# Will this change to a Trainium2 kernel pass its check?

The kernel runs 3 model parts in a row (falcon, hunyuan, whisper) on the 8 cores of one Trainium2 chip. It is written with Tile and Bass and kept as a source tree under src/, which a build step joins into one file. The check builds it, runs it in the instruction-level simulator with the race detector on, and compares the outputs with a reference. The source before the change passes.

## The change

~~~diff
--- a/src/hunyuan/ffn.py
+++ b/src/hunyuan/ffn.py
@@ -41,7 +41,7 @@
             env.nc.vector.tensor_tensor(t, ps, self.gate[0:n, c], ALU.mult)
             env.nc.vector.tensor_tensor(self.y[:, c], t, self.x[0:n, c], ALU.add)
         gens = [sums.run(self.pieces, m0, count, slice(0, n), close, banks, sum_banks, stream, early) for m0, count in chunks]
-        return gens[0] if len(gens) == 1 else ffn.lagged(gens, len(recv_at))
+        return gens[0] if len(gens) == 1 else ffn.lagged(gens, len(recv_at) - 1)
 ALL_CHUNKS = ((0, D // 128),)
 assert NEXT + MORE == 96 and CHUNKS
 
--- a/src/hunyuan/stages.py
+++ b/src/hunyuan/stages.py
@@ -189,17 +189,17 @@
         part.y = self.y_next = env.tile("h_y_next", [NEXT, D], BF, self.map.hand.start)
         self.y_more = env.tile("h_y_more", [MORE, D], BF, self.xb_at)
         self.more = Part(env, "h_more", MORE, self.x_more, self.gates[1], self.y_more)
-        with self.more.opened(self.map.more.again()) as send:
-            send(self.more_t)
-        env.fill(8.0)
+        env.fill(5.5)
         run(part.up(self.b_up, 1, span, (0, 1, 2)))
         down = part.down(self.late_rows[2], ALL_CHUNKS, span.sub(MH * 4 * NEXT * 8), span, (0, 1, 2), (3, 4, 5), early=True)
         run(until_sent(down))
-        env.fill(6.0)
-        env.filler.add(self.feed_more(self.map.more_hid.again()))
+        env.fill(5.5)
         with env.exchange.open(x) as ex:
             run(down)
             ex.gather(self.y_next[:, 0:x.shape[1]], "R p f -> S (R p) f")
+        with self.more.opened(self.map.more.again()) as send:
+            send(self.more_t)
+        return self.feed_more(self.map.more_hid.again())
     def feed_more(self, span):
         env = self.env
         yield from self.more.up(self.b_up, 2, span, (6, 7), last=True)
--- a/src/sbuf_map.py
+++ b/src/sbuf_map.py
@@ -35,7 +35,7 @@
         self.next = at(p0, 10752, "rows for the next layer")
         self.more = at(p0 + 10752, HALL, "the other rows, gathered")
         self.more_hid = at(self.audio.end, 2560 + 8192, "hidden of the other rows")
-        self.small3 = at(self.keep.start, 8192 + 5760, "third layer's small tiles")
+        self.small3 = at(self.keep.start + 1024, 8192 + 5760, "third layer's small tiles")
         self.rows3 = at(self.mem.start, quarter, "third layer's rows")
         self.temp3 = self.tail
 
--- a/src/schedule.py
+++ b/src/schedule.py
@@ -49,10 +49,9 @@
     hunyuan.norm3()
     x_at = sbuf_map.hand.start + D * 2
     x = env.tile("w_x", [WT, WD], BF, x_at)
-    hunyuan.feed_next(x[:])
-    env.fill(4.0)
+    more = hunyuan.feed_next(x[:])
     def close():
         env.filler.finish()
         hunyuan.store()
-    whisper.run(x, x_at, falcon.store, close)
+    whisper.run(x, x_at, more, falcon.store, close)
 
--- a/src/whisper/stages.py
+++ b/src/whisper/stages.py
@@ -34,7 +34,7 @@
         env.nc.vector.tensor_copy(b_ck[:, 0:2], two["b"])
         env.nc.vector.tensor_copy(b_ck[:, 2:3], one["b"])
         yield from cross_kv.run(env, self.mems, self.b_cv, b_ck[:], self.k_t, self.v, self.mem_at, self.map.frames_t, banks)
-    def run(self, x, y_at, quiet, close):
+    def run(self, x, y_at, more, quiet, close):
         env, ins, nc, cols = self.env, self.env.ins, self.env.nc, self.cols
         keep, span, temp = self.map.small3.again(), self.map.rows3.again(), self.map.temp3
         x1 = env.tile("w_x1", [T, D], F32, keep)
@@ -47,7 +47,8 @@
         h = env.tile("w_h", [128, KD, T], BF, keep)
         nc.gpsimd.memset(v[:], 1.0)
         cross_kv.swap(env, self.k_t, self.v)
-        norm_turn(env, h, x, EPS, cols["g_a"], cols["b_a"], temp.again(), "w_n", (4, 5), 6.0)
+        norm_turn(env, h, x, EPS, cols["g_a"], cols["b_a"], temp.again(), "w_n", (4, 5), 9.0)
+        env.filler.add(more)
         names = ["w_wqkv0", f"w_wqkv{KD // 2}"]
         ps = self_attn.project(env, h, [env.stream.take(n) for n in names], bias, 3, (0, 1, 2))
         env.stream.done(*names)
~~~

## Review

The change moves self.small3 1024 bytes up from self.keep.start in src/sbuf_map.py and defers the calls around self.more in src/hunyuan/stages.py. The first question, from the hunk in src/sbuf_map.py, is which regions lie around keep, small3, more, more_hid and hand, and with what sizes.

~~~text
$ cat -n src/sbuf_map.py | sed -n '1,60p'
1	from src.common.arena import Span
2	from src.falcon.ffn import RECVS, SENDS, SLOT
3	TOTAL = 212736
4	CONST, RING, HAND, KEEP = 2560, 57 * 1024, 5632, 27 * 1024
5	SMALL, ATT = 10 * 1024, 25088
6	HALL = 16896
7	X1 = 8192
8	class SbufMap:
9	    def __init__(self):
10	        span = Span(0, TOTAL, "sbuf")
11	        self.const, self.ring = span.sub(CONST, "constants"), span.sub(RING, "ring")
12	        self.hand = span.sub(HAND, "hand-over")
13	        self.keep = span.sub(KEEP, "kept")
14	        self.work = work = span.sub(span.left, "work")
15	        w, rest = work.start, work.start + SMALL + ATT
16	        assert ATT == HALL + X1
17	        def at(start, size, name):
18	            assert start + size <= work.end, name
19	            return Span(start, size, name)
20	        self.hall = at(w + SMALL, HALL, "h of all tokens")
21	        self.late_x = at(rest, 16384, "x1, xb and rows")
22	        p0 = rest + 16384
23	        quarter = (SENDS + RECVS) * SLOT // 4
24	        self.exps = at(p0, quarter, "P of head 0"), at(p0 + 2 * quarter, quarter, "P of head 1")
25	        self.pads = at(p0 + quarter, quarter, "self attention")
26	        self.mem = at(p0 + 3 * quarter, quarter, "audio frames")
27	        self.qkv = at(p0 + 4 * quarter, 14592, "q, k, v and mix")
28	        self.b_down = at(self.qkv.end, 3072, "row of w_down")
29	        self.tail = at(work.end - 12288, 12288, "rows and first norm")
30	        self.cross = at(p0, 3 * quarter, "cross attention")
31	        assert self.b_down.end <= self.tail.start
32	        self.audio = at(w, SMALL + HALL - 2560, "cross keys and values")
33	        self.audio_w = at(w + SMALL + HALL, 8192, "w_ck"), at(work.end - 8192, 8192, "w_cv")
34	        self.frames_t = self.audio.end, self.qkv.start + 11008
35	        self.next = at(p0, 10752, "rows for the next layer")
36	        self.more = at(p0 + 10752, HALL, "the other rows, gathered")
37	        self.more_hid = at(self.audio.end, 2560 + 8192, "hidden of the other rows")
38	        self.small3 = at(self.keep.start, 8192 + 5760, "third layer's small tiles")
39	        self.rows3 = at(self.mem.start, quarter, "third layer's rows")
40	        self.temp3 = self.tail
~~~

Answered: keep begins at 2560 + 58368 + 5632 = 66560 and runs to 94208 (line 13). The new small3 is 67584 to 81536, more_hid starts at audio.end, and more follows next. The hunk in src/whisper/stages.py uses small3 as keep: which tiles does run put there?

~~~text
$ cat -n src/whisper/stages.py | sed -n '1,80p'
1	from src.common.arena import Span
2	from src.common.norms import norm_turn
3	from src.common.types import BF, F32
4	from src.common.vectors import Columns, row, rows_of
5	from src.whisper import cross, cross_kv, ffn, plan, self_attn, wide
6	from src.whisper.config import D, E, EPS, G, HALF, HEADS, KD, R_TILES, SCALE, T, V_W
7	class Whisper:
8	    def __init__(self, env, sbuf_map):
9	        self.env, self.map = env, sbuf_map
10	    def make_room(self):
11	        env = self.env
12	        self.keep = self.map.audio.again()
13	        self.k_t = env.tile("w_ck_t", [128, 2, HEADS, HALF], BF, self.keep)
14	        self.v = env.tile("w_cv", [128, R_TILES, HEADS, V_W], BF, self.keep)
15	    def fetch_vectors(self):
16	        env, ins, temp = self.env, self.env.ins, Span(self.map.hand.start + 4096, 1536)
17	        vec = [(n, ins[f"whisper_{n}"], 128) for n in ("g_a", "b_a", "g_c", "b_c", "g_m", "b_m")]
18	        cb = ins["whisper_b_ck"]
19	        self.vec = [Columns(env, "w_vec", vec, temp), Columns(env, "w_bck2", [("b", cb[0:256], 128)], temp),
20	                    Columns(env, "w_bck1", [("b", cb[256:G], 64)], temp)]
21	        self.b_cv = row(env, "w_bcv", ins["whisper_b_cv"], temp)
22	    def fetch(self):
23	        for load, span in zip(plan.loads_before(self.env.ins), self.map.audio_w):
24	            self.env.stream.side(load, span.start)
25	        mem = self.map.mem.start
26	        self.mem_at, self.mems = (mem, mem + 2560, mem + 5120), {}
27	        for j in range(3):
28	            cross_kv.fetch(self.env, self.mems, j, self.mem_at)
29	        cross_kv.constant_rows(self.env, self.k_t)
30	    def before(self, banks):
31	        env = self.env
32	        self.cols, two, one = (v.turn(self.keep, banks[0]) for v in self.vec)
33	        b_ck = env.tile("w_bck", [128, 3], F32, self.keep)
34	        env.nc.vector.tensor_copy(b_ck[:, 0:2], two["b"])
35	        env.nc.vector.tensor_copy(b_ck[:, 2:3], one["b"])
36	        yield from cross_kv.run(env, self.mems, self.b_cv, b_ck[:], self.k_t, self.v, self.mem_at, self.map.frames_t, banks)
37	    def run(self, x, y_at, quiet, close):
38	        env, ins, nc, cols = self.env, self.env.ins, self.env.nc, self.cols
39	        keep, span, temp = self.map.small3.again(), self.map.rows3.again(), self.map.temp3
40	        x1 = env.tile("w_x1", [T, D], F32, keep)
41	        b_cq, b_up, b_down = (row(env, f"w_b{n}", ins[f"whisper_b_{n}"], keep) for n in ("cq", "up", "down"))
42	        bias = rows_of(env, "w_bqkv", [ins[f"whisper_b_{n}"] for n in "qkv"], span)
43	        b_o, b_co = (row(env, f"w_b{n}", ins[f"whisper_b_{n}"], span) for n in ("o", "co"))
44	        q_t, k_t = (env.tile(n, [128, HEADS, T], BF, keep) for n in ("w_q", "w_k"))
45	        v = env.tile("w_v", [T, HEADS, V_W], BF, keep)
46	        mix = env.tile("w_mix", [T, HEADS, E], BF, keep)
47	        h = env.tile("w_h", [128, KD, T], BF, keep)
48	        nc.gpsimd.memset(v[:], 1.0)
49	        cross_kv.swap(env, self.k_t, self.v)
50	        norm_turn(env, h, x, EPS, cols["g_a"], cols["b_a"], temp.again(), "w_n", (4, 5), 6.0)
51	        names = ["w_wqkv0", f"w_wqkv{KD // 2}"]
52	        ps = self_attn.project(env, h, [env.stream.take(n) for n in names], bias, 3, (0, 1, 2))
53	        env.stream.done(*names)
54	        t = temp.again()
55	        self_attn.to_rows(env, q_t, ps[0], SCALE, t, 3)
56	        self_attn.to_rows(env, k_t, ps[1], 1.0, t, 4)
57	        env.evac.copy(v[:, :, 0:E], ps[2][:].rearrange("p (h e) -> p h e", h=HEADS))
58	        env.fill(0.5)
59	        self_attn.attend(env, q_t, k_t, v, mix, t, (5, 3, 4))
60	        t = temp.again()
61	        every = wide.gather_mix(env, mix, t, 4)
62	        env.fill(6.0)
63	        wide.project(env, "o", every, b_o, x, x1, t, 0)
64	        norm_turn(env, h, x1[:], EPS, cols["g_c"], cols["b_c"], temp.again(), "w_n", (4, 5), 11.0)
65	        t = temp.again()
66	        q_t = env.tile("w_cq", [128, HEADS, T], BF, t)
67	        nc.gpsimd.memset(q_t[E:128, :, :], 0.0)
68	        ps = self_attn.project(env, h, [env.stream.take("w_wcq")], b_cq, 1, (0,))
69	        env.stream.done("w_wcq")
70	        env.fill(1.0)
71	        self_attn.to_rows(env, q_t, ps[0], SCALE, t, 4)
72	        env.fill(1.0)
73	        quiet()
74	        cross.attend(env, q_t, self.k_t, self.v, mix, t, (0, 2), 4, (0, 1), 5)
75	        t = temp.again()
76	        every = wide.gather_mix(env, mix, t, 4)
77	        env.fill(6.0)
78	        wide.project(env, "co", every, b_co, x1, x1, t, 0)
79	        norm_turn(env, h, x1[:], EPS, cols["g_m"], cols["b_m"], temp.again(), "w_n", (4, 5), 11.0)
80	        close()
~~~

The hunk in src/hunyuan/stages.py moves the more.opened block behind the gather of feed_next and returns the feed_more generator. The question is what stands around it: where the tiles y_next, y_more, more_t and x_more are placed.

~~~text
$ cat -n src/hunyuan/stages.py | sed -n '145,224p'
145	        att.scores(0, 0)
146	        for g in range(HEADS // 4):
147	            if g + 1 < HEADS // 4:
148	                att.scores(g + 1, 2 * ((g + 1) % 2))
149	            env.fill(1.5)
150	            att.sums(g, 4, 5)
151	            upto = (g + 1) * N4 // 128
152	            turn_all(env, mix_t[:, done:upto, :], flat[:, 128 * done:], OWN, 128, upto - done, (4,))
153	            done = upto
154	        def take(n, ps):
155	            at, width = BLOCKS3[n]
156	            c = slice(at, at + width)
157	            nc.vector.tensor_tensor(self.x1[:, c], ps, self.x1[:, c], ALU.add)
158	            nc.vector.bn_stats(self.stats[:, n, :], self.x1[:, c])
159	        names = [f"h_wco{k}" for k in range(KD)]
160	        cross.output(env, mix_t, lambda k: env.stream.take(names[k])[:, 0, :], b_co, names, take, (0, 1, 2))
161	    def norm3(self):
162	        env, nc, span = self.env, self.env.nc, Span(self.map.qkv.start + 8448, 6144)
163	        temp = Span(self.map.cross.start + 12288, 6144)
164	        self.next_t = env.tile("h_next_t", [128, KD, NEXT], BF, span)
165	        self.more_t = env.tile("h_more_t", [128, KD, MORE], BF, span)
166	        self.x_more = env.tile("h_x_more", [MORE, D], F32, self.map.late_x.start + D * 6)
167	        mv, inv = env.tile("h_n3_mv", [OWN, 2], F32, temp), env.tile("h_n3_inv", [OWN, 1], F32, temp)
168	        xn = env.tile("h_n3_xn", [OWN, D], BF, temp)
169	        nc.vector.bn_aggr(mv[:], self.stats[:])
170	        inv_sqrt(env, inv[:], mv[:, 1:2], EPS, temp, "h_n3")
171	        normalize(env, xn[:], self.x1[:], mv[:, 0:1], inv[:])
172	        env.fill(5.0)
173	        parts = [env.bank("h_n3_ps", [128, 6, OWN], BF, b) for b in (4, 5)]
174	        for k in range(KD):
175	            nc.tensor.transpose(parts[k // 6][:, k % 6, :], xn[:, 128 * k:128 * k + 128], env.consts.ident[0:OWN, 0:OWN])
176	        def modulate_part(dst, t0, n):
177	            for k in range(KD):
178	                c = slice(k, k + 1)
179	                env.evac.affine(dst[:, k, :], parts[k // 6][:, k % 6, t0:t0 + n], self.mod[4][:, c], self.mod[3][:, c])
180	        self.part = Part(env, "h_next", NEXT, self.x1, self.gates[1])
181	        with self.part.opened(self.map.next.again()) as send:
182	            modulate_part(self.next_t, 0, NEXT)
183	            send(self.next_t)
184	        modulate_part(self.more_t, NEXT, MORE)
185	        nc.gpsimd.dma_start(out=self.x_more[:], in_=self.x1[NEXT:OWN, :])
186	    def feed_next(self, x):
187	        env, part, span = self.env, self.part, self.map.next.again()
188	        span.take(part.bytes)
189	        part.y = self.y_next = env.tile("h_y_next", [NEXT, D], BF, self.map.hand.start)
190	        self.y_more = env.tile("h_y_more", [MORE, D], BF, self.xb_at)
191	        self.more = Part(env, "h_more", MORE, self.x_more, self.gates[1], self.y_more)
192	        with self.more.opened(self.map.more.again()) as send:
193	            send(self.more_t)
194	        env.fill(8.0)
195	        run(part.up(self.b_up, 1, span, (0, 1, 2)))
196	        down = part.down(self.late_rows[2], ALL_CHUNKS, span.sub(MH * 4 * NEXT * 8), span, (0, 1, 2), (3, 4, 5), early=True)
197	        run(until_sent(down))
198	        env.fill(6.0)
199	        env.filler.add(self.feed_more(self.map.more_hid.again()))
200	        with env.exchange.open(x) as ex:
201	            run(down)
202	            ex.gather(self.y_next[:, 0:x.shape[1]], "R p f -> S (R p) f")
203	    def feed_more(self, span):
204	        env = self.env
205	        yield from self.more.up(self.b_up, 2, span, (6, 7), last=True)
206	        yield from self.more.down(self.late_rows[2], CHUNKS, self.map.next.again(), span, (6, 7), (6, 7), "late")
207	        env.stream.done(*[f"h_wdn{m}" for m in range(0, MH, 2)])
208	        self.every = env.nc.dram_tensor("hunyuan_every", [8, OWN, D], BF, addr_space="Shared")
209	        env.exchange.run([(self.every[:, 0:NEXT, :], self.y_next[:], {"repeat": "R p f -> S R p f"}),
210	                          (self.every[:, NEXT:OWN, :], self.y_more[:], {"repeat": "R p f -> S R p f"})], "late")
211	    def store(self):
212	        for block in BLOCKS[0:2]:
213	            dst, src = rows_in_order(self.every, *block, D)(self.env.outs[1])
214	            self.env.nc.sync.dma_start(out=dst, in_=src)
~~~

The whisper lines gave small3 users: x1, three rows, q_t, k_t, v, mix and h in whisper run lines 40 to 47; feed_more, deferred, still reads b_up, and its part was given gates[1]. They did not show where gates, xb_at and mod lie. From map.keep in src/sbuf_map.py and self.gates in src/hunyuan/stages.py: who places tiles in keep, and from which line?

~~~text
$ grep -rnE 'map\.(keep|small3|late_x|more|more_hid|hand|tail|next|hall|audio|rows3|temp3|mem)\b|self\.(gates|xb_at|mod|b_up|late_rows) ?[,=]|Span\(' src
src/hunyuan/stages.py:18:        keep = sbuf_map.keep.again()
src/hunyuan/stages.py:41:        self.b_up = self.vec[1].turn(self.small, banks[1])["b"]
src/hunyuan/stages.py:49:        raw, self.gates = modulate.fetch(self.env, every, span, temp)
src/hunyuan/stages.py:53:        self.mod = modulate.columns(self.env, *self.mod_at, bank)
src/hunyuan/stages.py:55:        env, ins, temp = self.env, self.env.ins, self.map.tail.again()
src/hunyuan/stages.py:59:        self.h = env.tile("h_hall", [128, KD, T], BF, self.map.hall.start)
src/hunyuan/stages.py:91:        env, nc, att, mix, span = self.env, self.env.nc, self.att, self.mix, self.map.late_x.again()
src/hunyuan/stages.py:92:        self.x1, self.xb_at = env.tile("h_x1", [OWN, D], F32, span), span.take(D * 2)
src/hunyuan/stages.py:95:        self.late_rows = b_cq, b_co, row(env, "h_bdown", env.ins["hunyuan_b_down"], self.map.b_down.again())
src/hunyuan/stages.py:162:        env, nc, span = self.env, self.env.nc, Span(self.map.qkv.start + 8448, 6144)
src/hunyuan/stages.py:163:        temp = Span(self.map.cross.start + 12288, 6144)
src/hunyuan/stages.py:166:        self.x_more = env.tile("h_x_more", [MORE, D], F32, self.map.late_x.start + D * 6)
src/hunyuan/stages.py:181:        with self.part.opened(self.map.next.again()) as send:
src/hunyuan/stages.py:187:        env, part, span = self.env, self.part, self.map.next.again()
src/hunyuan/stages.py:189:        part.y = self.y_next = env.tile("h_y_next", [NEXT, D], BF, self.map.hand.start)
src/hunyuan/stages.py:192:        with self.more.opened(self.map.more.again()) as send:
src/hunyuan/stages.py:195:        run(part.up(self.b_up, 1, span, (0, 1, 2)))
src/hunyuan/stages.py:199:        env.filler.add(self.feed_more(self.map.more_hid.again()))
src/hunyuan/stages.py:205:        yield from self.more.up(self.b_up, 2, span, (6, 7), last=True)
src/hunyuan/stages.py:206:        yield from self.more.down(self.late_rows[2], CHUNKS, self.map.next.again(), span, (6, 7), (6, 7), "late")
src/sbuf_map.py:10:        span = Span(0, TOTAL, "sbuf")
src/sbuf_map.py:19:            return Span(start, size, name)
src/whisper/stages.py:12:        self.keep = self.map.audio.again()
src/whisper/stages.py:16:        env, ins, temp = self.env, self.env.ins, Span(self.map.hand.start + 4096, 1536)
src/whisper/stages.py:25:        mem = self.map.mem.start
src/whisper/stages.py:39:        keep, span, temp = self.map.small3.again(), self.map.rows3.again(), self.map.temp3
src/schedule.py:34:    env.filler.add(hunyuan.before(sbuf_map.hall.again(), (6, 7)))
src/schedule.py:41:    falcon.down_first(sbuf_map.hand.again())
src/schedule.py:50:    x_at = sbuf_map.hand.start + D * 2
src/common/arena.py:16:        return Span(self.take(size), size, name or self.name)
src/common/arena.py:18:        return Span(self.start, self.end - self.start, self.name)
src/common/arena.py:20:        return Span(self.at, self.end - self.at, self.name)
src/falcon/stages.py:84:        before_mix(Span(plan.rest.start + 48 * 1024, plan.rest.end - plan.rest.start - 48 * 1024))
src/falcon/stages.py:120:        mine = Span(self.plan.rest.start + 70912, 4096)
~~~

The call cross_kv.swap in whisper run line 49 now follows feed_next with the more.opened block sent later, and norm_turn follows it. The question is what swap does in src/whisper/cross_kv.py, and which memory it receives into.

~~~text
$ cat -n src/whisper/cross_kv.py | sed -n '1,75p'
1	from src.common.turn import turn_all
2	from src.common.types import BF, F32
3	from src.common.vectors import add_row
4	from src.whisper.config import CHUNKS, D, E, G, HALF, HEADS, KD, R_TILES, V_W
5	def constant_rows(env, k_t):
6	    c, n = env.consts, 2 * HEADS * HALF
7	    flat = k_t[:].rearrange("p s h r -> p (s h r)")
8	    zeros = c.idle[E:128, :].unsqueeze(1).broadcast_to([128 - E, n // 256, 256])
9	    env.stream.load(flat[E:128, :].rearrange("p (a b) -> p a b", b=256), zeros)
10	    ones = c.ones[E:E + 2, :].unsqueeze(1).broadcast_to([2, n // 128, 128])
11	    env.stream.load(flat[E:E + 2, :].rearrange("p (a b) -> p a b", b=128), ones)
12	def fetch(env, mems, j, mem_at):
13	    if j < R_TILES // 2:
14	        mems[j] = env.tile("w_mem", [128, D], BF, mem_at[j % len(mem_at)])
15	        env.stream.load(mems[j][:], env.ins["whisper_mem"][128 * j:128 * j + 128, :])
16	def run(env, mems, b_cv, b_ck, k_t, v, mem_at, mem_t_at, banks):
17	    nc, tiles = env.nc, R_TILES // 2
18	    nc.gpsimd.memset(v[:, :, :, E:V_W], 1.0)
19	    w_ck, w_cv = env.stream.take("w_wck"), env.stream.take("w_wcv")
20	    turned = {}
21	    def turn(j, part):
22	        if j < tiles:
23	            if not part:
24	                turned[j] = env.tile("w_mem_t", [128, KD, 128], BF, mem_t_at[j % 2])
25	            k = slice(5 * part, 5 * part + 5)
26	            turn_all(env, turned[j][:, k, :], mems[j][:, 640 * part:], 128, 128, 5, banks[0:1])
27	            if part:
28	                fetch(env, mems, j + len(mem_at), mem_at)
29	    turn(0, 0)
30	    yield 0.4
31	    turn(0, 1)
32	    yield 0.4
33	    for j in range(tiles):
34	        mem_t, cols = turned[j], slice(128 * j, 128 * j + 128)
35	        ps = env.bank("w_cv_ps", [128, G], F32, banks[1])
36	        add_row(env, ps[:], b_cv[:], 128)
37	        for k in range(KD):
38	            nc.tensor.matmul(ps[:], mem_t[:, k, :], w_cv[:, k, :], start=False, stop=k == KD - 1)
39	        env.evac.copy(v[:, j, :, 0:E], ps[:].rearrange("p (h e) -> p h e", h=HEADS))
40	        yield 2.0
41	        for c, (at, width) in enumerate(CHUNKS):
42	            ps = env.bank("w_ck_ps", [128, 128], F32, banks[c % 2])
43	            for k in range(KD):
44	                nc.tensor.matmul(ps[0:width, :], w_ck[:, k, at:at + width], mem_t[:, k, :], start=k == 0, stop=k == KD - 1)
45	            for i in range(width // E):
46	                p = slice(E * i, E * i + E)
47	                env.evac.affine(k_t[0:E, 0, at // E + i, cols], ps[p, :], 1.0, b_ck[p, c:c + 1])
48	            yield 0.9
49	            if c == 1:
50	                turn(j + 1, 0)
51	                yield 0.4
52	        turn(j + 1, 1)
53	        yield 0.4
54	def swap(env, k_t, v):
55	    half = R_TILES // 2
56	    k, frames = k_t[0:E, :, :, :].rearrange("p s h r -> p s (h r)"), "p j h e -> p (j h e)"
57	    env.exchange.swap_pair([(k[:, 1, :], k[:, 0, :]), (v[:, half:, :, :].rearrange(frames), v[:, 0:half, :, :].rearrange(frames))], "pair")
~~~

The grep placed hunyuan tiles in map.keep from line 18 of src/hunyuan/stages.py; swap ends in env.exchange.swap_pair of k_t and v under the name pair, with no receive memory outside them. The question is which tiles lie in keep from 66560 on, in which order and of which size, and where self.small and mod_at lie.

~~~text
$ cat -n src/hunyuan/stages.py | sed -n '12,90p'
12	                                TILES, V_W)
13	from src.hunyuan.ffn import ALL_CHUNKS, Part
14	from src.hunyuan.self_attn import SelfAttention
15	class Hunyuan:
16	    def __init__(self, env, sbuf_map):
17	        self.env, self.map = env, sbuf_map
18	        keep = sbuf_map.keep.again()
19	        self.small = keep.sub(1024)
20	        self.keep = keep.sub(keep.left)
21	    def fetch(self, temp):
22	        env, ins = self.env, self.env.ins
23	        w_mod, w_ckv = plan.loads_before(ins)
24	        env.stream.side(w_ckv, temp)
25	        self.text = cross_kv.inputs(env, temp)
26	        self.cond = modulate.inputs(env, temp)
27	        self.w_up0 = plan.up_loads(ins)[0]
28	        self.vec = (Columns(env, "h_gain", [(n, ins[f"hunyuan_g_{n}"], E) for n in ("qn", "kn", "cqn", "ckn")], self.small),
29	                    Columns(env, "h_bup", [("b", ins["hunyuan_b_up"], 128)], self.small))
30	        env.stream.side(w_mod, self.keep.start)
31	    def before(self, temp, banks):
32	        env, keep = self.env, self.keep
33	        span = temp.sub(6 * 1024)
34	        temp = temp.sub(temp.left)
35	        self.k_all = env.tile("h_k_all", [128, 8, MINE, MEM], BF, keep)
36	        self.v_all = env.tile("h_v_all", [128, 8, 2, MINE, V_W], BF, keep)
37	        g = self.vec[0].turn(self.small, banks[0])
38	        for n in g:
39	            env.nc.vector.tensor_scalar_mul(g[n], g[n], ROOT * (SCALE if "q" in n else 1.0))
40	        self.gain = {n: v[0:E, :] for n, v in g.items()}
41	        self.b_up = self.vec[1].turn(self.small, banks[1])["b"]
42	        yield 0.1
43	        silu = modulate.condition(env, self.cond[0], span, banks[0])
44	        self.finish_kv = yield from cross_kv.run(env, *self.text, self.gain["ckn"], self.k_all, self.v_all, temp, banks)
45	        every = yield from modulate.compute(env, silu, self.cond[1], span, banks)
46	        self.mod_at = every, keep.sub(keep.left), span
47	    def send_before(self):
48	        every, span, temp = self.mod_at
49	        raw, self.gates = modulate.fetch(self.env, every, span, temp)
50	        self.finish_kv()
51	        self.mod_at = raw, span
52	    def modulation(self, bank):
53	        self.mod = modulate.columns(self.env, *self.mod_at, bank)
54	    def attention_input(self, x):
55	        env, ins, temp = self.env, self.env.ins, self.map.tail.again()
56	        self.x = x
57	        self.rows = rows_of(env, "h_bqkv", [ins[f"hunyuan_b_{n}"] for n in "qkv"], temp), row(env, "h_bo", ins["hunyuan_b_o"], temp)
58	        mine = env.tile("h_ht", [128, KD, OWN], BF, temp)
59	        self.h = env.tile("h_hall", [128, KD, T], BF, self.map.hall.start)
60	        @contextmanager
61	        def opened():
62	            with env.exchange.open(self.h[:].rearrange("p k (r t) -> p k r t", t=OWN)) as ex:
63	                yield lambda: ex.gather(mine[:], "R p k t -> S p k R t")
64	        norm_turn(env, mine, x, EPS, self.mod[1], self.mod[0], temp, "h_n1", (0, 1), 6.0, opened)
65	        env.stream.hold(self.h[:])
66	    def projections(self, between):
67	        env, nc, span = self.env, self.env.nc, self.map.qkv.again()
68	        q, k = (env.tile(n, [128, MINE, T], BF, span) for n in ("h_q", "h_k"))
69	        v = env.tile("h_v", [128, TILES, MINE, V_W], BF, span)
70	        self.mix = env.tile("h_mix", [OWN, 8, MINE, E], BF, span)
71	        nc.gpsimd.memset(q[64:128, :, :], 0.0)
72	        nc.gpsimd.memset(k[64:128, :, :], 0.0)
73	        nc.gpsimd.memset(k[M_ROW:M_ROW + 2, :, :], 1.0)
74	        nc.gpsimd.memset(v[:, :, :, E:V_W], 1.0)
75	        project = qkv.Project(env, self.h, self.rows[0], (self.gain["qn"], self.gain["kn"]), q, k, v, self.map.exps)
76	        ps = project.multiply(0, (0, 1, 2, 3), 4)
77	        for pair in range(qkv.PAIRS):
78	            n = project.norm(pair, ps)
79	            if pair + 1 < qkv.PAIRS:
80	                ps = project.multiply(pair + 1, (0, 1, 2, 3), 4)
81	            else:
82	                env.stream.done("h_wqkv")
83	                env.fill(3.0)
84	            if pair == 0:
85	                between()
86	            else:
87	                env.fill(2.0)
88	            project.turn(pair, n, (5, 6))
89	        self.att = SelfAttention(env, q, k, v, self.map.pads.again(), self.map.exps)
90	    def attention(self, whisper):
~~~

The exchange calls in the printed lines are exchange.open with ex.gather, exchange.run with the name late, and swap_pair. The question is where src/ defines swap_pair and open, and where the filler is defined with fill, add and finish.

~~~text
$ grep -rnE 'def (swap_pair|open|opened|run|fill|add|finish|gather|done|take|until_sent|lagged|sent)\b|"late"|"pair"|^class |^RINGS|D = |NEXT|sub\(' src/common
src/common/owners.py:1:NEXT, MORE, REST = 12, 84, 32
src/common/owners.py:2:OWN2 = NEXT + MORE
src/common/owners.py:3:BLOCKS = ((0, NEXT, 0), (NEXT, MORE, 8 * NEXT), (OWN2, REST, 8 * OWN2))
src/common/arena.py:7:class Span:
src/common/arena.py:10:    def take(self, size):
src/common/arena.py:15:    def sub(self, size, name=None):
src/common/arena.py:24:class Arena:
src/common/stream.py:3:class Load:
src/common/stream.py:21:class Stream:
src/common/stream.py:59:    def take(self, name):
src/common/stream.py:62:    def done(self, *names, last=None):
src/common/order.py:5:def run(gen):
src/common/order.py:17:class Fill:
src/common/order.py:20:    def add(self, gen):
src/common/order.py:22:    def fill(self, us):
src/common/order.py:36:    def finish(self, count=None):
src/common/evac.py:2:class Evac:
src/common/consts.py:3:class Consts:
src/common/vectors.py:2:class Columns:
src/common/env.py:1:class Env:
src/common/env.py:6:    def fill(self, us):
src/common/ffn.py:44:class Sums:
src/common/ffn.py:48:    def run(self, pieces, m0, count, rows, close, banks, sum_banks, stream=None, early=False):
src/common/ffn.py:78:def until_sent(gen):
src/common/ffn.py:83:def lagged(gens, lag, before_last=None):
src/common/exchange.py:5:class Open:
src/common/exchange.py:14:    def gather(self, in_, pattern="R p f -> S p R f"):
src/common/exchange.py:18:class Exchange:
src/common/exchange.py:22:    def open(self, *outs, stream=None):
src/common/exchange.py:25:    def run(self, moves, stream=None):
src/common/exchange.py:28:    def gather(self, out, in_, pattern="R p f -> S p R f", stream=None):
src/common/exchange.py:32:    def swap_pair(self, moves, stream):
src/common/types.py:11:QUAD = ("core_a", "core_b")
src/common/pipeline.py:3:class Pipeline:
src/common/pipeline.py:7:    def run(self, name, count, shape, banks, steps, evacuate, reads, writes):
~~~

Answered: self.small with b_up takes 66560 to 67584 (lines 19, 41), so the new small3 misses it; k_all, v_all and mod data follow. Gates are unplaced so far. The changed fill times matter for generators: the grep pointed to Fill in src/common/order.py lines 17 to 36. How does fill spend its time, and what leaves a generator unfinished?

~~~text
$ cat -n src/common/order.py | sed -n '1,45p'
1	from collections import deque
2	from concourse import mybir
3	from src.common.types import F32
4	WARM_US, WARM_BANK = 0.133, 7
5	def run(gen):
6	    for _ in gen:
7	        pass
8	def merge(main, other, ahead=0):
9	    gens = [other] * ahead + [main]
10	    for g in gens:
11	        next(g, None)
12	    live = [main, other]
13	    while live:
14	        for g in list(live):
15	            if next(g, live) is live:
16	                live.remove(g)
17	class Fill:
18	    def __init__(self, env):
19	        self.env, self.queue = env, deque()
20	    def add(self, gen):
21	        self.queue.append(gen)
22	    def fill(self, us):
23	        while self.queue and us > 0:
24	            took = next(self.queue[0], None)
25	            if took is None:
26	                self.queue.popleft()
27	            else:
28	                us -= took
29	        self.warm(us)
30	    def warm(self, us):
31	        n = int(us / WARM_US)
32	        if n > 0:
33	            ps, zeros = self.env.bank("warm_ps", [128, 256], F32, WARM_BANK), self.env.consts.idle
34	            for _ in range(n):
35	                self.env.nc.tensor.matmul(ps[:], zeros[:, 0:128], zeros, start=True, stop=True)
36	    def finish(self, count=None):
37	        for _ in range(len(self.queue) if count is None else count):
38	            run(self.queue.popleft())
39	def behind(env, inst, other):
40	    env.tc.add_manual_dep(getattr(inst, "ins", inst), other.ins.name, mybir.DependencyInfo(mybir.DependencyClass.Sync, mybir.DependencyReason.DATA), reason="order")
41	def pe_us(columns, matmuls=0):
42	    return columns / 1950.0 + 0.003 * matmuls
~~~

Whisper.before fills k_t and v by a generator with yields in src/whisper/cross_kv.py lines 30 to 53, and attention in src/hunyuan/stages.py line 90 receives whisper. The question is where that generator is added to the filler, and which fill times in attention and the cross stage come before norm3.

~~~text
$ cat -n src/hunyuan/stages.py | sed -n '90,145p'
90	    def attention(self, whisper):
91	        env, nc, att, mix, span = self.env, self.env.nc, self.att, self.mix, self.map.late_x.again()
92	        self.x1, self.xb_at = env.tile("h_x1", [OWN, D], F32, span), span.take(D * 2)
93	        self.xb = env.tile("h_xb", [OWN, D], BF, self.xb_at)
94	        b_cq, b_co = (row(env, f"h_b{n}", env.ins[f"hunyuan_b_{n}"], span) for n in ("cq", "co"))
95	        self.late_rows = b_cq, b_co, row(env, "h_bdown", env.ins["hunyuan_b_down"], self.map.b_down.again())
96	        def close(head):
97	            with env.exchange.open(mix[:, :, head, :]) as ex:
98	                run(att.pending)
99	                ex.all_to_all(att.rows[:, :, head, :])
100	        run(att.row_max(0, (0, 2)))
101	        env.fill(1.5)
102	        att.max_rows(0, 6)
103	        env.fill(1.0)
104	        merge(att.head(0, (2,), (4, 5)), att.row_max(1, (0,)), 1)
105	        att.max_rows(1, 6)
106	        close(0)
107	        run(att.head(1, (0, 2), (4, 5)))
108	        env.fill(0.5)
109	        close(1)
110	        env.filler.finish()
111	        flat, mix_t = mix[:].rearrange("p r h e -> p (r h e)"), env.tile("h_mixt", [128, KD, OWN], BF, self.map.exps[1].start)
112	        temp = env.tile("h_gated", [OWN, D], F32, self.map.exps[0].start)
113	        env.filler.warm(4.5)
114	        for i, (k0, count) in enumerate(((0, 4), (4, 4), (8, 3))):
115	            turn_all(env, mix_t[:, k0:k0 + count, :], flat[:, 128 * k0:], OWN, 128, count, (4 + i % 2,))
116	        def take(n, ps):
117	            at, width = BLOCKS3[n]
118	            c = slice(at, at + width)
119	            nc.vector.tensor_tensor(temp[:, c], ps, self.gates[0][:, c], ALU.mult)
120	            nc.vector.tensor_tensor(self.xb[:, c], temp[:, c], self.x[:, c], ALU.add)
121	            nc.gpsimd.tensor_tensor(self.x1[:, c], temp[:, c], self.x[:, c], ALU.add)
122	        names = [f"h_wo{k}" for k in range(KD)]
123	        cross.output(env, mix_t, lambda k: env.stream.take(names[k])[:, 0, :], self.rows[1], names, take, (0, 1, 2), f"h_wcq{KD - 1}")
124	        whisper.make_room()
125	        whisper.fetch()
126	        env.stream.pump()
127	        env.filler.add(whisper.before((6, 7)))
128	    def cross_attention(self):
129	        env, nc = self.env, self.env.nc
130	        span = self.map.cross.again()
131	        env.stream.side(self.w_up0, self.map.qkv.start)
132	        b_cq, b_co, self.b_down = self.late_rows
133	        x_t, mix_t = (env.tile(n, [128, KD, OWN], BF, span) for n in ("h_xt", "h_mixt"))
134	        q_t = env.tile("h_cq", [128, HEADS, OWN], BF, span)
135	        nc.gpsimd.memset(q_t[64:128, :, :], 0.0)
136	        mix = env.tile("h_cmix", [OWN, HEADS, E], BF, span)
137	        self.stats = env.tile("h_n3_st", [OWN, 3, 6], F32, span)
138	        temp = span.sub(15 * 1024)
139	        for i, (k0, count) in enumerate(((0, 4), (4, 4), (8, 3))):
140	            env.filler.warm(1.0)
141	            turn_all(env, x_t[:, k0:k0 + count, :], self.xb[:, 128 * k0:], OWN, 128, count, (4 + i % 2,))
142	        cross.queries(env, x_t, b_cq, self.gain["cqn"], q_t, temp.again(), (0, 1, 2, 3), (4, 5))
143	        att = cross.Attend(env, q_t, self.k_all, self.v_all, mix, temp.again())
144	        flat, done = mix[:].rearrange("p h e -> p (h e)"), 0
145	        att.scores(0, 0)
~~~

Answered: whisper.before joins the filler in line 127 after finish in line 110, fill pays yields until its time is spent and never drains the rest, and warms with the remainder. If it is still queued at swap, unfilled keys can go out. The question is each fill time in src/hunyuan and the values of HEADS, MINE and MEM.

~~~text
$ grep -rnE '\.fill\(|yield lambda|^(R_TILES|MEM|MINE|HEADS|E|T|R|G|CHUNKS|D|MH|KD|V_W|BLOCKS3)\b.*=|filler\.(fill|add|finish)|(gates?|raw|out|mod)[a-z_]*(, [a-z_]+)* = .*tile' src/hunyuan
src/hunyuan/stages.py:63:                yield lambda: ex.gather(mine[:], "R p k t -> S p k R t")
src/hunyuan/stages.py:83:                env.fill(3.0)
src/hunyuan/stages.py:87:                env.fill(2.0)
src/hunyuan/stages.py:101:        env.fill(1.5)
src/hunyuan/stages.py:103:        env.fill(1.0)
src/hunyuan/stages.py:108:        env.fill(0.5)
src/hunyuan/stages.py:110:        env.filler.finish()
src/hunyuan/stages.py:127:        env.filler.add(whisper.before((6, 7)))
src/hunyuan/stages.py:149:            env.fill(1.5)
src/hunyuan/stages.py:172:        env.fill(5.0)
src/hunyuan/stages.py:194:        env.fill(8.0)
src/hunyuan/stages.py:198:        env.fill(6.0)
src/hunyuan/stages.py:199:        env.filler.add(self.feed_more(self.map.more_hid.again()))
src/hunyuan/cross.py:29:        env.fill(2.5)
src/hunyuan/config.py:2:T, D, HID = 768, 1408, 6144
src/hunyuan/config.py:4:HEADS, E = 16, 88
src/hunyuan/config.py:5:MINE = 2
src/hunyuan/config.py:6:KD, MH = D // 128, HID // 8 // 128
src/hunyuan/config.py:7:MEM, MEM_D = 256, 1024
src/hunyuan/config.py:13:BLOCKS3 = ((0, 512), (512, 512), (1024, 384))
src/hunyuan/config.py:14:CHUNKS = ((0, 3), (3, 3), (6, 3), (9, 2))
src/hunyuan/config.py:16:V_W = E + 2
src/hunyuan/modulate.py:24:    out = env.tile("h_mod_row", [1, WIDTH], F32, temp)
src/hunyuan/modulate.py:40:    raw = env.tile("h_mod_raw", [6 * KD, 128], F32, temp)
src/hunyuan/ffn.py:15:            yield lambda mine: ex.gather(mine[:].rearrange("p k t -> p (k t)"))
~~~

The generator in src/whisper/cross_kv.py runs R_TILES // 2 rounds over CHUNKS, whose values no printed line has shown. The question is what src/whisper defines for R_TILES, HALF, G, E and CHUNKS, since R_TILES and CHUNKS give the sum of the yields that the fill calls before swap have to pay.

~~~text
$ grep -rnE = src/whisper/config.py
1:T, D, HID = 96, 1280, 5120
2:HEADS, E = 5, 64
3:G = HEADS * E
4:KD, MH = D // 128, HID // 8 // 128
5:MEM = 1536
6:R_TILES = MEM // 128
7:HALF = MEM // 2
8:EPS = 1e-5
9:SCALE = 0.125
10:N4 = D // 4
11:CHUNKS = ((0, 128), (128, 128), (256, 64))
12:M_ROW = E
13:V_W = E + 2
14:SLICE = D // 8
~~~

Answered: R_TILES is 1536 // 128 = 12, so six rounds of 2.0 + 0.9 + 0.9 + 0.4 + 0.9 + 0.4 = 5.5, with 0.4 + 0.4 ahead, need 33.8. The gates tile was not shown. The question is which other fills in src/ spend time before swap, and in which function of src/hunyuan/cross.py line 29 stands.

~~~text
$ grep -rnE '(^|[^a-z])fill\(|^ *(def|class) (queries|output|Attend|scores|sums|multiply|norm|norm_turn)\b|for .*BLOCKS3|us=|, us\b' src
src/hunyuan/stages.py:83:                env.fill(3.0)
src/hunyuan/stages.py:87:                env.fill(2.0)
src/hunyuan/stages.py:101:        env.fill(1.5)
src/hunyuan/stages.py:103:        env.fill(1.0)
src/hunyuan/stages.py:108:        env.fill(0.5)
src/hunyuan/stages.py:149:            env.fill(1.5)
src/hunyuan/stages.py:172:        env.fill(5.0)
src/hunyuan/stages.py:194:        env.fill(8.0)
src/hunyuan/stages.py:198:        env.fill(6.0)
src/hunyuan/cross.py:17:def queries(env, x_t, bias, gain, q_t, span, banks, turn_banks):
src/hunyuan/cross.py:29:        env.fill(2.5)
src/hunyuan/cross.py:32:class Attend:
src/hunyuan/cross.py:38:    def scores(self, g, bank):
src/hunyuan/cross.py:48:    def sums(self, g, turn_bank, out_bank):
src/hunyuan/cross.py:53:def output(env, mix_t, weight, bias, names, take, banks, last=None):
src/hunyuan/self_attn.py:37:        def sums():
src/hunyuan/qkv.py:12:    def multiply(self, pair, banks, v_bank):
src/hunyuan/qkv.py:28:    def norm(self, pair, qks):
src/whisper/stages.py:58:        env.fill(0.5)
src/whisper/stages.py:62:        env.fill(6.0)
src/whisper/stages.py:70:        env.fill(1.0)
src/whisper/stages.py:72:        env.fill(1.0)
src/whisper/stages.py:77:        env.fill(6.0)
src/whisper/cross.py:18:            env.fill(1.0)
src/whisper/cross.py:26:    env.fill(1.0)
src/whisper/ffn.py:19:    env.fill(1.0)
src/whisper/ffn.py:32:    env.fill(5.0)
src/schedule.py:53:    env.fill(4.0)
src/common/order.py:22:    def fill(self, us):
src/common/order.py:30:    def warm(self, us):
src/common/env.py:6:    def fill(self, us):
src/common/env.py:7:        self.filler.fill(us)
src/common/norms.py:45:def norm_turn(env, out, x, eps, scale, shift, span, name, banks, fill=0.0, opened=nullcontext):
src/common/norms.py:50:    env.fill(fill)
src/falcon/stages.py:102:    def output(self):
src/falcon/stages.py:111:        env.fill(2.5)
src/falcon/stages.py:129:        env.fill(6.0)
src/falcon/alibi.py:5:def fill(engine, tile, value):
src/falcon/alibi.py:8:    fill(env.nc.vector, plan.k[E:K_AUG, :, :], 0)
src/falcon/alibi.py:9:    fill(env.nc.vector, plan.k[E:E + 2, :, :], 1)
(46 lines in all)
~~~

The grep gave hunyuan/cross.py line 29, fill 2.5 inside a block of queries, but not how often it runs, and 6 of 46 lines stayed unprinted. The loop count, falcon fills, the gates tile and the stream ring therefore stay open. The question for the check is whether swap reads k_t before whisper.before has written its last columns.

## Verdict

1. The change sends more_t later, adds feed_more after the first Whisper norm, and cuts the fills before swap from 8.0 + 6.0 + 4.0 to 5.5 + 5.5.
2. b_up: self.small is 66560 to 67584 (src/hunyuan/stages.py 19, 41); small3 now starts at 67584. It covers k_all, 8192 bytes, and v_all, 5760 bytes (35, 36). Closed for b_up; the place of gates was not read, open.
3. k_t and v: whisper.before joins the queue at line 127, after finish at 110. It needs 0.8 + 6 x 5.5 = 33.8 (src/whisper/cross_kv.py 30 to 53). Fill stops when its time is spent (src/common/order.py 22 to 28), and no printed finish stands between line 127 and swap.
4. The fills read are 4 x 1.5, 5.0, 5.5 and 5.5, so 22.0, plus 2.5 per pass of src/hunyuan/cross.py 29. With overshoot, one or two passes leave the generator near 26.6 or 30.3, with keys of the last frames unwritten; three or four passes would write them all. With one or two, the old fills reach 33.8. The pass count was not read.
5. The swap at src/whisper/stages.py 49 then likely sends unwritten columns of k_t. This weighs most and stays open on the count; bad read is the likely result, wrong values the alternative.
6. Room in the stream ring was not read, open.

Forecast: bad read.

## The check

~~~text
tile_stack_falcon_hunyuan_whisper.py: 47 modules, 2040 lines
E   concourse.bass_interp.WorkerFailure: Worker process crashed during simulation: 1 (exit code 1), 2 (exit code 1), 4 (exit code 1), 5 (exit code 1), 6 (exit code 1), 7 (exit code 1), 8 (exit code 1)
E   Worker 1 raised RuntimeError: Attempt to read data for sbuf tensor w_ck_t_4745 (id: 290) accessed memory that's potentially conflicting with
E     - f_bo_1294 (debug: Some(OpDebugInfo(OpDebugInfoData { op_name: None, tensorizer_id: None, filename: Some("tile_stack_falcon_hunyuan_whisper.py"), lineno: Some(47), bass_funcname: Some("common_arena__Arena.tile"), kernel_name: Some("test_tile_stack_falcon_hunyuan_whisper:timed_kernel"), 
E     - f_bdn_1296 (debug: Some(OpDebugInfo(OpDebugInfoData { op_name: None, tensorizer_id: None, filename: Some("tile_stack_falcon_hunyuan_whisper.py"), lineno: Some(47), bass_funcname: Some("common_arena__Arena.tile"), kernel_name: Some("test_tile_stack_falcon_hunyuan_whisper:timed_kernel"), 
E    [len(self.mem_ids) = 448]
E   caused by RuntimeError: in instruction I-5931: OpDebugInfo(OpDebugInfoData { op_name: None, tensorizer_id: None, filename: Some("tile_stack_falcon_hunyuan_whisper.py"), lineno: Some(295), bass_funcname: Some("common_exchange__Exchange.swap_pair"), kernel_name: Some("test_tile_stack_falcon_hunyuan_whisper:timed_kernel"), 
E   (The other workers' errors are in this exception's `raised`, and on stderr.)
1 failed
~~~

## Finding the cause

The run stopped in swap_pair on a read of w_ck_t over bytes of f_bo and f_bdn, as items 4 and 5 of the verdict weighed; the loop count of the 2.5 fill had stayed open. From src/hunyuan/cross.py line 29 in the last grep: in which loop does that fill stand and how many times does it run?

~~~text
$ cat -n src/hunyuan/cross.py | sed -n '15,60p'
15	        at, width = self.blocks[n]
16	        self.env.nc.tensor.matmul(self.ps[n][:], lhs, self.weight(k)[:, at:at + width], start=False, stop=stop)
17	def queries(env, x_t, bias, gain, q_t, span, banks, turn_banks):
18	    names = [f"h_wcq{k}" for k in range(KD)]
19	    dense = Dense(env, lambda k: env.stream.take(names[k])[:, 0, :], bias, [(N4 * n, N4) for n in range(4)], banks)
20	    qn = env.tile("h_cqn", [OWN, HEADS, E], BF, span)
21	    for half in range(2):
22	        for k in range(KD):
23	            for n in (2 * half, 2 * half + 1):
24	                dense.add(n, k, x_t[:, k, :], k == KD - 1)
25	            if half:
26	                env.stream.done(names[k])
27	        head_norm(env, qn[:, 8 * half:8 * half + 8, :], [dense.ps[n][:] for n in (2 * half, 2 * half + 1)], 4, E, EPS, span.sub(3328), "h_cq")
28	    for half in range(2):
29	        env.fill(2.5)
30	        h = slice(8 * half, 8 * half + 8)
31	        turn_all(env, q_t[:, h, :], qn[:, h, :].rearrange("p h e -> p (h e)"), OWN, E, 8, turn_banks[half:half + 1], scale=gain)
32	class Attend:
33	    def __init__(self, env, q_t, k_all, v_all, mix, span):
34	        self.env, self.q_t, self.k_all, self.v_all, self.mix = env, q_t, k_all, v_all, mix
35	        self.low, self.inv = (env.tile(n, [OWN, HEADS], F32, span) for n in ("h_clow", "h_cinv"))
36	        self.p = env.tile("h_cp", [OWN, HEADS, MEM], BF, span)
37	        self.p_t = env.tile("h_cpt", [128, HEADS, 2, OWN], BF, span)
38	    def scores(self, g, bank):
39	        env, nc = self.env, self.env.nc
40	        ps = env.bank("h_cs_ps", [OWN, 4, MEM], F32, bank)
41	        for i in range(4):
42	            h = 4 * g + i
43	            nc.tensor.matmul(ps[:, i, :], self.q_t[:, h, :], self.k_all[:, h // 2, h % 2, :], start=True, stop=True)
44	        nc.vector.tensor_reduce(self.low[:, 4 * g:4 * g + 4], ps[:], AX.X, ALU.max, negate=True)
45	        for i in range(4):
46	            h = 4 * g + i
47	            nc.scalar.activation(self.p[:, h, :], ps[:, i, :], ACTF.Exp, bias=self.low[:, h:h + 1])
48	    def sums(self, g, turn_bank, out_bank):
49	        env, h = self.env, slice(4 * g, 4 * g + 4)
50	        turn_all(env, self.p_t[:, h, :, :].rearrange("p h j t -> p (h j) t"), self.p[:, h, :].rearrange("p h r -> p (h r)"), OWN, 128, 8, [turn_bank])
51	        run(weigh(env, lambda h: [((j, h), self.p_t[:, h, j, :]) for j in range(2)],
52	                  lambda jh: self.v_all[:, jh[1] // 2, jh[0], jh[1] % 2, 0:E + 1], h, E, self.mix[:, h, :], self.inv[:, h], out_bank))
53	def output(env, mix_t, weight, bias, names, take, banks, last=None):
54	    dense = Dense(env, weight, bias, BLOCKS3, banks)
55	    early = KD - 3
56	    for k in range(early):
57	        for n in range(3):
58	            dense.add(n, k, mix_t[:, k, :], False)
59	        env.stream.done(names[k], last=last)
60	    for n in range(3):
~~~

The message names swap_pair and w_ck_t, so the queue state at swap decides, and falcon has fills at lines 111 and 129 that the grep printed without their callers. The question is the order of calls in src/schedule.py between the attention of Hunyuan and whisper.run, and whether a falcon fill or a finish stands there.

~~~text
$ cat -n src/schedule.py | sed -n '18,58p'
18	from src.whisper.stages import Whisper
19	def run(tc, ins, outs):
20	    pools = tc.sbuf_pool(name="sbuf", bufs=1), tc.psum_pool(name="psum", bufs=1)
21	    with pools[0] as sbuf, pools[1] as psum, tc.manual_schedule(engines={ENG.SP, ENG.PE, ENG.Pool}):
22	        env, sbuf_map = Env(tc, ins, outs, Arena(sbuf, psum)), SbufMap()
23	        env.consts = Consts(env, sbuf_map.const)
24	        env.exchange, env.evac, env.filler = Exchange(env), Evac(env), Fill(env)
25	        env.stream, env.pipeline = Stream(env, sbuf_map.ring), Pipeline(env)
26	        ffn = falcon_plan.ffn_loads(ins)
27	        env.stream.plan(falcon_plan.qkv_loads(ins) + falcon_plan.out_loads(ins) + ffn[:3] + ffn[4:-1])
28	        env.stream.plan(hunyuan_plan.loads(ins) + whisper_plan.loads(ins))
29	        layers(env, sbuf_map)
30	def layers(env, sbuf_map):
31	    falcon, hunyuan, whisper = Falcon(env, sbuf_map), Hunyuan(env, sbuf_map), Whisper(env, sbuf_map)
32	    falcon.projections()
33	    falcon.attention(hunyuan.fetch)
34	    env.filler.add(hunyuan.before(sbuf_map.hall.again(), (6, 7)))
35	    falcon.output()
36	    falcon.send()
37	    def send_before():
38	        env.filler.finish()
39	        hunyuan.send_before()
40	    falcon.up({1: send_before, 3: lambda: hunyuan.modulation(6)})
41	    falcon.down_first(sbuf_map.hand.again())
42	    whisper.fetch_vectors()
43	    hunyuan.attention_input(falcon.y[0:OWN, 0:D])
44	    env.filler.finish()
45	    hunyuan.projections(falcon.sum_columns)
46	    env.filler.add(falcon.close())
47	    hunyuan.attention(whisper)
48	    hunyuan.cross_attention()
49	    hunyuan.norm3()
50	    x_at = sbuf_map.hand.start + D * 2
51	    x = env.tile("w_x", [WT, WD], BF, x_at)
52	    more = hunyuan.feed_next(x[:])
53	    def close():
54	        env.filler.finish()
55	        hunyuan.store()
56	    whisper.run(x, x_at, more, falcon.store, close)
~~~

A cure that finishes the generator must also respect the memory it uses: the map puts mem at p0 + 3 * quarter and more at p0 + 10752 with HALL = 16896 bytes. The question is which values SENDS, RECVS and SLOT have, since they give quarter and show whether more and mem share bytes.

~~~text
$ grep -rnE 'SENDS|RECVS|SLOT' src/falcon
src/falcon/stages.py:139:        at = [self.slots.take(ffn.SLOT) for _ in range(ffn.SENDS + ffn.RECVS)]
src/falcon/stages.py:140:        self.down = ffn.Down(env, self.b_down, self.x1, self.y, self.hid_x, self.hid_y, self.hid_b, at[:ffn.SENDS], at[ffn.SENDS:])
src/falcon/ffn.py:8:SLOT, SENDS, RECVS = 3 * OWN2 * 8 * 2, 4, 4
~~~

Answered: the 2.5 fill runs twice, once per half, and between src/hunyuan/stages.py line 127 and swap the printed lines show no fill beyond this one and those already counted, and no finish. SLOT is 3 x 96 x 8 x 2 = 4608, quarter 9216, so mem starts at p0 + 27648, where more ends: they share no bytes. The question is whether draining the generator before whisper.run cures the read.

The message names a read of w_ck_t in swap_pair that finds bytes of f_bo and f_bdn, so k_t had columns not yet written. whisper.before needs 0.8 + 6 x 5.5 = 33.8 of fill. From src/hunyuan/stages.py line 127 the fills are 2 x 2.5 (src/hunyuan/cross.py 28 and 29), 4 x 1.5, 5.0, 5.5 and 5.5; by decimal sums in whole yields they reach 5.9 after the two of 2.5, 13.8 after the four of 1.5, then 19.3, 24.8 and 30.3, inside the last round. There v is written (src/whisper/cross_kv.py 39) but not k_t (47). The change cut 8.0 and 6.0 to 5.5 each and removed fill(4.0) from src/schedule.py, and no finish stands between src/hunyuan/stages.py line 127 and swap.

~~~diff
--- a/src/schedule.py
+++ b/src/schedule.py
@@ -50,6 +50,7 @@
     x_at = sbuf_map.hand.start + D * 2
     x = env.tile("w_x", [WT, WD], BF, x_at)
     more = hunyuan.feed_next(x[:])
+    env.filler.finish()
     def close():
         env.filler.finish()
         hunyuan.store()
~~~

The rest of whisper.before is emitted ahead of swap, so k_t is complete when it is read. feed_more is not yet in the queue and keeps its later place. The check likely passes; the room in the stream ring and the place of gates were not read.

~~~text
tile_stack_falcon_hunyuan_whisper.py: 47 modules, 2041 lines
Relative error of output 0 in the simulator: 4.585e-03
Relative error of output 1 in the simulator: 4.955e-03
Relative error of output 2 in the simulator: 6.580e-03
1 passed
~~~

## Why

whisper.before writes k_t piece by piece, as Fill.fill in src/common/order.py pays for its yields; they sum to 33.8. The change cut 8.0 and 6.0 to 5.5 each in feed_next and dropped fill(4.0) in src/schedule.py. By decimal sums in whole yields, the fills then end at 30.3, where v of the last round is emitted but not its k_t columns. The changed kernel stopped in swap_pair, on a read of w_ck_t potentially conflicting with f_bo and f_bdn. Adding env.filler.finish() before whisper.run, and nothing else, made it pass; the runs do not isolate how much each of the three fill changes contributed. In these versions, swap passed where all writes of k_t had been emitted before it, by the fills alone or with a finish, and failed where the fills ended short of them.

Read before the verdict: src/sbuf_map.py:1-60, src/whisper/stages.py:1-80, src/hunyuan/stages.py:145-224, src/whisper/cross_kv.py:1-75, src/hunyuan/stages.py:12-90, src/common/order.py:1-45, src/hunyuan/stages.py:90-145.
